# Will this change to a Trainium2 kernel pass its check?

The kernel runs 3 model parts in a row (granite350, mixerl, yuan) on the 8 cores of one Trainium2 chip. It is written with Tile and Bass and kept as a source tree under src/, which a build step joins into one file. The check builds it, runs it in the instruction-level simulator with the race detector on, and compares the outputs with a reference. The source before the change passes.

## The change

~~~diff
--- a/src/granite350/front.py
+++ b/src/granite350/front.py
@@ -55,7 +55,7 @@
     for h in range(2):
         S.pe.wait(S.dve, flipped[h])
         done = accumulate(S, nc, ar.bank(2)[:, 0:256], [(m.hT[:, i, :], w[:, i, :]) for i in range(4 * h, 4 * h + 4)], first=h == 0, last=h == 1)
-    warm.keep(S, nc, k, 5, 14)
+    warm.keep(S, nc, k, 5, 22)
     S.dve.wait(S.pe, done)
     S.dve.wait(S.pool, r1)
     a, b = m.rope_a[:, 0:256], m.rope_b[:, 0:256]
--- a/src/granite350/mlp.py
+++ b/src/granite350/mlp.py
@@ -103,7 +103,7 @@
 def output(S, nc, k, e):
     m, own = k.g, rows(e, True)
     k.y0_ready = []
-    for n, (line, eng) in enumerate(((S.dve, nc.vector), (S.pool, nc.gpsimd))):
+    for n, (line, eng) in enumerate(((S.dve, nc.vector), ((S.pool, nc.gpsimd), (S.dve, nc.vector))[e])):
         half = slice(512 * n, 512 * n + 512)
         k.y0_ready.append((line, line.settle(eng.tensor_tensor(m.y0[own, half], m.got[own, half], m.x1[own, half], op=ALU.add))))
         S.leave(line, m.y0, m.got, m.x1)
--- a/src/granite350/order.py
+++ b/src/granite350/order.py
@@ -19,7 +19,8 @@
         query.run(S, nc, k)
     for out, src in ((g.kall, g.kr), (g.vall, g.v)):
         ex.send(out[:], src[:], **rows_to_all)
-    k.stream.batch("w_o1", gains[1], rows, *own, "w_down1", sent=(g.kr, g.v))
+    k.stream.batch("w_q1", sent=(g.kr,))
+    k.stream.batch("w_o1", gains[1], rows, *own, "w_down1", sent=(g.v,))
     with k.beats.section("granite_own") as S:
         attention.run(S, nc, k)
         mixout.run(S, nc, k)
--- a/src/mixerl/channels.py
+++ b/src/mixerl/channels.py
@@ -3,29 +3,30 @@
 from src.common.types import ACT, BF, F32
 from src.mixerl import config as C
 from src.yuan import fold as yuan_fold
-NORM_BANKS = (4, 5, 4)
+NORM_BANKS = (6, 7, 0)
 def factors(S, nc, k):
     m, c = k.m, k.consts
     for j in range(C.TILES):
         last = nc.vector.bn_aggr(m.small[:, 16 * j : 16 * j + 2], m.x2full[:, :, 384 + 12 * j : 396 + 12 * j].bitcast(F32))
     came = S.dve.mark(last)
     S.pe.wait(S.dve, came)
-    warm.keep(S, nc, k, 7, 12)
+    warm.keep(S, nc, k, 5, 12)
     S.pool.wait(S.dve, came)
     var = m.small[:, 0 : 16 * C.TILES].rearrange("p (j s) -> p j s", s=16)[:, :, 1]
     S.dve.wait(S.pool, norms.rsqrt(S, nc, var, var, 1.0, C.EPS, c.half[:].broadcast_to((128, C.TILES))))
-def norm(S, nc, k, tiles):
-    m, c, ar = k.m, k.consts, k.arena
-    for j in tiles:
-        src = m.x2full[:, :, 128 * j : 128 * j + 128]
-        h = S.dve.mark(norms.apply(nc, m.hj[j][:].rearrange("p (c f) -> p c f", c=8), src, m.small[:, 16 * j : 16 * j + 2]))
-        S.pe.wait(S.dve, h)
-        out = ar.bank(NORM_BANKS[j]).bitcast(BF)
-        cols = m.hj[j][:].rearrange("p (q i) -> p i q", i=8)
-        t = transpose.blocks(S, nc, c.ident, [out[:, 128 * i : 128 * i + 128] for i in range(8)], [cols[:, i, :] for i in range(8)])
-        line, copy = ((S.act, nc.scalar.copy), (S.dve, nc.vector.tensor_copy))[j > 0]
-        line.wait(S.pe, t)
-        k.hT_ready[j] = (line, line.mark(copy(m.hT[:, :, 128 * j : 128 * j + 128], out.rearrange("p (i t) -> p i t", i=8))))
+def apply(S, nc, k, j):
+    m = k.m
+    src = m.x2full[:, :, 128 * j : 128 * j + 128]
+    return S.dve.mark(norms.apply(nc, m.hj[j][:].rearrange("p (c f) -> p c f", c=8), src, m.small[:, 16 * j : 16 * j + 2]))
+def turn(S, nc, k, j, normed):
+    m, c = k.m, k.consts
+    S.pe.wait(S.dve, normed)
+    out = k.arena.bank(NORM_BANKS[j]).bitcast(BF)
+    cols = m.hj[j][:].rearrange("p (q i) -> p i q", i=8)
+    t = transpose.blocks(S, nc, c.ident, [out[:, 128 * i : 128 * i + 128] for i in range(8)], [cols[:, i, :] for i in range(8)])
+    line, copy = ((S.act, nc.scalar.copy), (S.dve, nc.vector.tensor_copy))[j > 0]
+    line.wait(S.pe, t)
+    k.hT_ready[j] = (line, line.mark(copy(m.hT[:, :, 128 * j : 128 * j + 128], out.rearrange("p (i t) -> p i t", i=8))))
 def up(S, nc, k, group):
     m, ar = k.m, k.arena
     w = k.stream.tiles["m_up"]
@@ -57,24 +58,27 @@
     k.hT_ready = {}
     scaled = yuan_fold.scale(S, nc, k, 3)
     factors(S, nc, k)
-    norm(S, nc, k, C.FIRST)
+    for j in C.FIRST:
+        turn(S, nc, k, j, apply(S, nc, k, j))
+    normed = apply(S, nc, k, 2)
     S.dve.wait(S.act, scaled)
     yuan_fold.add(S, nc, k, 3)
     up(S, nc, k, C.FIRST)
+    S.pe.wait(S.act, k.gelu_done[0])
+    turn(S, nc, k, 2, normed)
     for j in C.FIRST:
         down(S, nc, k, j)
     k.gelu_done = []
-    S.leave(S.pe, m.hT, c.ident, c.zeros, k.stream.tiles["m_up"], *ar.pairs[0:2], *m.hj[0:2])
+    S.leave(S.pe, m.hT, c.ident, c.zeros, k.stream.tiles["m_up"], *ar.pairs[0:2], *m.hj)
     S.leave(S.act, m.hT, m.gc, m.b_up, *ar.pairs[0:2])
-    S.leave(S.dve, m.x2full, m.hT, m.small, *ar.pairs[0:2], *m.hj[0:2])
+    S.leave(S.dve, m.x2full, m.hT, m.small, *ar.pairs[0:2], *m.hj)
     S.leave(S.pool, m.small, c.half)
 def last(S, nc, k):
-    m, c, ar = k.m, k.consts, k.arena
-    norm(S, nc, k, C.LAST)
+    m, ar = k.m, k.arena
+    k.hT_ready = {j: (S.act, 0) for j in C.LAST}
     up(S, nc, k, C.LAST)
     k.gelu_done = []
     nc.scalar.preload_act_table(ACT.Silu)
-    S.leave(S.pe, m.hT, m.gc, c.ident, k.stream.tiles["m_up"], *ar.pairs[0:3], m.hj[2])
+    S.leave(S.pe, m.hT, m.gc, k.stream.tiles["m_up"], *ar.pairs[0:2])
     S.leave(S.act, m.gc, m.b_up, *ar.pairs[0:2])
-    S.leave(S.dve, m.x2full, m.hT, m.small, m.hj[2], ar.pairs[2])
 
--- a/src/mixerl/order.py
+++ b/src/mixerl/order.py
@@ -25,8 +25,10 @@
     with section("granite_late_down") as S:
         mlp.late_down(S, nc, k)
     yuan_fold.section(k, 2, 3)
+    with section("yuan_pad") as S:
+        yuan_hidden.pad_weights(S, nc, k)
     ex.pair(g.got[mlp.rows(mlp.LATE, True), :], g.part[mlp.rows(mlp.LATE, False), :])
-    warm.waiting(k, 6, 12)
+    warm.waiting(k, 5, 12)
     k.stream.batch("y_in6", sent=(m.x2b,))
     with section("mixer_channels") as S:
         channels.first(S, nc, k)
@@ -35,19 +37,17 @@
     k.stream.batch("y_in7", sent=m.part[0:2])
     with section("mixer_last") as S:
         channels.last(S, nc, k)
-    yuan_fold.section(k, 4, 5)
-    warm.waiting(k, 7, 8)
+    with section("granite_late_output") as S:
+        mlp.output(S, nc, k, mlp.LATE)
     with section("mixer_output") as S:
         output.first(S, nc, k)
     ex.gather_rows(m.y1[0], m.y1o[0])
-    with section("yuan_pad") as S:
-        yuan_hidden.pad_weights(S, nc, k)
     k.stream.batch("y_down2", sent=m.y1o[0:1])
     with section("mixer_down2") as S:
         channels.down(S, nc, k, 2)
     ex.scatter(m.got[2], m.part[2])
-    yuan_fold.section(k, 5, 8)
-    with section("granite_late_output") as S:
-        mlp.output(S, nc, k, mlp.LATE)
-    warm.waiting(k, 7, 20)
+    with section("yuan_fold7") as S:
+        yuan_fold.on_pool(S, nc, k, 7)
+    yuan_fold.section(k, 4, 7)
+    warm.waiting(k, 7, 16)
 
--- a/src/yuan/fold.py
+++ b/src/yuan/fold.py
@@ -15,6 +15,12 @@
     w, first, second = _halves(k, i)
     S.dve.mark(nc.vector.scalar_tensor_tensor(first, first, k.g_y[:, i : i + 1], second, op0=ALU.mult, op1=ALU.add))
     S.leave(S.dve, w, k.consts.cols)
+def on_pool(S, nc, k, i):
+    w, first, second = _halves(k, i)
+    S.pool.settle(nc.gpsimd.tensor_scalar(second, second, k.g_y[:, 8 + i : 9 + i], None, op0=ALU.mult))
+    S.pool.settle(nc.gpsimd.tensor_scalar(first, first, k.g_y[:, i : i + 1], None, op0=ALU.mult))
+    S.pool.mark(nc.gpsimd.tensor_tensor(first, first, second, op=ALU.add))
+    S.leave(S.pool, w, k.consts.cols)
 def section(k, a, b, scaled=False):
     with k.beats.section(f"yuan_fold{a}") as S:
         for i in range(a, b):
--- a/src/yuan/plan.py
+++ b/src/yuan/plan.py
@@ -37,5 +37,5 @@
         for q in range(2):
             a, n = C.HID[2 * i + q]
             parts.append((w["w_down"][a : a + n, :], lambda t, q=q, n=n: t[0:n, q, :]))
-        stream.add(f"y_down{i}", [128, 2, C.DIM], parts, slot=(11, 12, 10)[i])
+        stream.add(f"y_down{i}", [128, 2, C.DIM], parts, slot=(11, 10, 12)[i])
 
~~~

## Review

The change moves several pieces of work at once: the transpose of token tile 2, a pool fold, slots of y_down, and the late output. The first question is which files src/ holds and how they are named, so that the memory and order of each piece can be located.

~~~text
$ wc -l src/*
    1 src/NAME
  206 src/build.py
   41 src/common/arena.py
   50 src/common/consts.py
   42 src/common/exchange.py
    5 src/common/matmul.py
   22 src/common/norms.py
    7 src/common/reduce.py
   38 src/common/section.py
   34 src/common/stream.py
    4 src/common/transpose.py
    5 src/common/types.py
   11 src/common/warm.py
   52 src/granite350/attention.py
    7 src/granite350/config.py
   70 src/granite350/front.py
   24 src/granite350/keys.py
   64 src/granite350/mixout.py
  109 src/granite350/mlp.py
   38 src/granite350/order.py
   67 src/granite350/plan.py
   56 src/granite350/probs.py
   52 src/granite350/query.py
   13 src/granite350/rope.py
   28 src/granite350/scores.py
   11 src/main.py
   79 src/mixerl/channels.py
    5 src/mixerl/config.py
   20 src/mixerl/fold.py
   10 src/mixerl/hand.py
   52 src/mixerl/order.py
   17 src/mixerl/output.py
   39 src/mixerl/plan.py
   35 src/mixerl/tokens.py
   19 src/results.py
   12 src/schedule.py
   46 src/setup.py
    5 src/yuan/config.py
   21 src/yuan/fold.py
   73 src/yuan/hidden.py
   34 src/yuan/norm.py
   24 src/yuan/order.py
    8 src/yuan/output.py
   40 src/yuan/plan.py
 1596 total
~~~

The listing shows 1596 lines in src/, with src/common/stream.py at 34 lines and src/common/section.py at 38 holding likely the weight streaming and the section scaffolding. This look asks how stream.batch, its sent argument and its slots are ordered.

~~~text
$ cat -n src/common/stream.py | sed -n '1,34p'
1	from src.common.arena import SLOT, SLOTS
2	from src.common.types import BF
3	RINGS = 16
4	class Stream:
5	    def __init__(self, arena, tc):
6	        self.tc, self.nc, self.arena, self.n, self.batches = tc, tc.nc, arena, 0, 0
7	        self.sems = [tc.alloc_semaphore(f"ring{i}") for i in range(RINGS)]
8	        self.plan, self.tiles = [], {}
9	    def add(self, name, shape, parts, slot=None):
10	        self.plan.append((name, shape, parts, len(self.plan) % SLOTS if slot is None else slot))
11	    def batch(self, *items, sent=()):
12	        self.batches += 1
13	        done = {}
14	        with self.tc.tile_critical(name=f"stream{self.batches}", done=done):
15	            if sent:
16	                self.nc.sync.clobber_nop([self.nc.sync.lower_ap(b[:]) for b in sent])
17	            for item in items:
18	                for eng, tile, sem, copies in self._upto(item) if isinstance(item, str) else [item]:
19	                    for out, src in copies:
20	                        eng.dma_start(out=out, in_=src).then_inc(sem, 16)
21	                    done.setdefault((sem, 16 * len(copies)), []).extend([tile[:], *(b[:] for b in sent)])
22	                    sent = ()
23	    def place(self, n):
24	        name, shape, parts, slot = self.plan[n]
25	        if name not in self.tiles:
26	            self.tiles[name] = self.arena.place(name, shape, BF, SLOT * slot)
27	        return self.tiles[name]
28	    def _upto(self, last):
29	        name = None
30	        while name != last:
31	            name, shape, parts, slot = self.plan[self.n]
32	            tile = self.place(self.n)
33	            yield self.nc.sync, tile, self.sems[self.n % RINGS], [(part(tile), src) for src, part in parts]
34	            self.n += 1
~~~

The listing names src/common/section.py with 38 lines, read here beside the stream file. This look asks how S.leave, mark, settle and wait are built, and what a section tells Tile about the tiles it uses.

~~~text
$ cat -n src/common/section.py | sed -n '1,38p'
1	class Line:
2	    def __init__(self, eng, sem):
3	        self.eng, self.sem, self.n, self.met = eng, sem, 0, {}
4	    def mark(self, inst):
5	        inst.then_inc(self.sem, 1)
6	        self.n += 1
7	        return self.n
8	    def settle(self, inst):
9	        self.wait(self, self.mark(inst))
10	        return self.n
11	    def wait(self, line, n):
12	        if n > self.met.get(line, 0):
13	            self.eng.wait_ge(line.sem, n)
14	            self.met[line] = n
15	class Section:
16	    def __init__(self, tc, sems, name):
17	        self.tc, self.name, self.done = tc, name, {}
18	        nc = tc.nc
19	        self.pe, self.act, self.dve, self.pool = (Line(e, s) for e, s in zip((nc.tensor, nc.scalar, nc.vector, nc.gpsimd), sems))
20	    def __enter__(self):
21	        self.body = self.tc.tile_critical(name=self.name, done=self.done)
22	        self.body.__enter__()
23	        return self
24	    def __exit__(self, *exc):
25	        for line in (self.pe, self.act, self.dve, self.pool):
26	            if line.n:
27	                self.done.setdefault((line.sem, line.n), [])
28	        return self.body.__exit__(*exc)
29	    def leave(self, line, *tensors):
30	        if line.n:
31	            self.done.setdefault((line.sem, line.n), []).extend(t[:] for t in tensors)
32	class Beats:
33	    def __init__(self, tc):
34	        self.tc, self.k = tc, 0
35	        self.sets = [[tc.alloc_semaphore(f"{e}{i}") for e in ("pe", "act", "dve", "pool")] for i in range(2)]
36	    def section(self, name):
37	        self.k += 1
38	        return Section(self.tc, self.sets[self.k % 2], name)
~~~

stream.py shows that batch walks the plan in order up to the named item and that sent tiles are released with the first tile loaded only. The question here is what src/granite350/plan.py lists for slots and in which order w_q1 and w_o1 stand.

~~~text
$ cat -n src/granite350/plan.py | sed -n '1,67p'
1	from types import SimpleNamespace
2	from src.common.arena import RECV
3	from src.common.types import BF, F32
4	ORDER = "(h p k) -> p h k"
5	def tensors(ar):
6	    def at(cell, name, shape, dtype=BF, at=0):
7	        return ar.cell(cell, "g_" + name, shape, dtype, at)
8	    return SimpleNamespace(
9	        x=at("x", "x", [128, 1024]),
10	        y0=at("y0", "y0", [128, 1024]),
11	        hT=at("hT", "hT", [128, 8, 128]),
12	        rope_a=at("rope_a", "rope_a", [128, 1024], F32),
13	        rope_b=at("rope_b", "rope_b", [128, 1024], F32),
14	        kr=at("kr", "kr", [128, 256]),
15	        v=at("v", "v", [128, 256]),
16	        qr=at("qr", "qr", [128, 1024]),
17	        vx=at("vx", "vx", [128, 8, 4, 65]),
18	        kT=at("kT", "kT", [128, 4, 8, 128]),
19	        kTp=ar.place("g_kTp", [128, 4, 6, 128], BF, RECV + 36928),
20	        qT=at("qT", "qT", [128, 4, 8, 4, 16]),
21	        p=[at("p", f"p{i}", [128, 512], at=1024 * i) for i in range(4)],
22	        mixT=at("mixT", "mixT", [128, 2, 4, 128]),
23	        mixN=at("mixN", "mixN", [128, 2, 4, 2, 64]),
24	        small=at("small", "small", [128, 64], F32),
25	        mrow=at("small", "mrow", [128, 16], at=256),
26	        junk0=at("mixT", "junk0", [128, 1024]),
27	        x1=at("rope_a", "x1", [128, 1024], F32),
28	        hidT=at("rope_b", "hidT", [128, 4, 4, 128]),
29	        x1b=at("qr", "x1b", [128, 1024]),
30	        xs=[at(cell, f"xs{e}", [128, 8, 64]) for e, cell in enumerate(("xo", "part"))],
31	        xr=[ar.place(f"g_xr{e}", [128, 8, 64], BF, RECV + 28736 + 1024 * e) for e in range(2)],
32	        xT=[at("hT", "xT0", [128, 8, 128]), at("qT", "xT1", [128, 8, 128], at=2048)],
33	        got=ar.place("g_got", [128, 1024], BF, RECV),
34	        fr=ar.place("g_fr", [128, 1], F32, RECV + 30784),
35	        fo=at("small2", "fo", [128, 1], F32, 448),
36	        sg=[at("p", f"sg{i}", [128, 512], F32, 2048 * i) for i in range(2)],
37	        hid=[at("mixN", f"hid{i}", [128, 512], at=1024 * i) for i in range(2)],
38	        junk=at("qT", "junk", [128, 1024]),
39	        part=at("xs", "part", [128, 1024]),
40	        kall=ar.place("g_kall", [128, 8, 256], BF, RECV),
41	        vall=ar.place("g_vall", [128, 8, 256], BF, RECV + 4096),
42	    )
43	def tile(x, t):
44	    return x.rearrange("p (h c k) -> p h k c", h=2, k=4)[:, t // 4, t % 4, :]
45	def loads(stream, w):
46	    def rows(name, h, cols=slice(0, 1024)):
47	        return w[name].rearrange("(h p k) n -> p h k n", h=2, k=4)[:, h, :, cols]
48	    def narrow(name):
49	        part = (w[name].rearrange("(h p k) n -> p h (k n)", h=2, k=4), lambda t: t[:].rearrange("p (h k) n -> p h (k n)", h=2))
50	        stream.add(name, [128, 8, 256], [part])
51	    def queries(n):
52	        parts = [(rows("w_q", h, slice(512 * n, 512 * n + 512)), lambda t, h=h: t[:, 4 * h : 4 * h + 4, :]) for h in range(2)]
53	        stream.add(f"w_q{n}", [128, 8, 512], parts)
54	    narrow("w_k")
55	    queries(0)
56	    narrow("w_v")
57	    queries(1)
58	    wo = w["w_o"].rearrange("(kp kv g e) n -> kp kv e g n", kp=2, kv=2, g=4)
59	    for kp in range(2):
60	        stream.add(f"w_o{kp}", [128, 4, 1024], [(wo[kp, kv], lambda t, kv=kv: t[64 * kv : 64 * kv + 64]) for kv in range(2)])
61	    for name in ("w_gate", "w_up"):
62	        for h in range(2):
63	            stream.add(f"{name}{h}", [128, 4, 1024], [(rows(name, h), lambda t: t[:])])
64	def loads_down(stream, w):
65	    down = w["w_down"].rearrange("(f p k) n -> f p k n", f=2, k=4)
66	    for f in range(2):
67	        stream.add(f"w_down{f}", [128, 4, 1024], [(down[f], lambda t: t[:])])
~~~

section.py shows two alternating semaphore sets and a done table with the last count of each engine line. It also shows that a wait on count 0 emits nothing, because met starts at 0, which matters for the new hT_ready entries. The question here is which PSUM banks, tiles and waits src/mixerl/channels.py uses before the change.

~~~text
$ cat -n src/mixerl/channels.py | sed -n '1,79p'
1	from src.common import norms, transpose, warm
2	from src.common.matmul import accumulate
3	from src.common.types import ACT, BF, F32
4	from src.mixerl import config as C
5	from src.yuan import fold as yuan_fold
6	NORM_BANKS = (4, 5, 4)
7	def factors(S, nc, k):
8	    m, c = k.m, k.consts
9	    for j in range(C.TILES):
10	        last = nc.vector.bn_aggr(m.small[:, 16 * j : 16 * j + 2], m.x2full[:, :, 384 + 12 * j : 396 + 12 * j].bitcast(F32))
11	    came = S.dve.mark(last)
12	    S.pe.wait(S.dve, came)
13	    warm.keep(S, nc, k, 7, 12)
14	    S.pool.wait(S.dve, came)
15	    var = m.small[:, 0 : 16 * C.TILES].rearrange("p (j s) -> p j s", s=16)[:, :, 1]
16	    S.dve.wait(S.pool, norms.rsqrt(S, nc, var, var, 1.0, C.EPS, c.half[:].broadcast_to((128, C.TILES))))
17	def norm(S, nc, k, tiles):
18	    m, c, ar = k.m, k.consts, k.arena
19	    for j in tiles:
20	        src = m.x2full[:, :, 128 * j : 128 * j + 128]
21	        h = S.dve.mark(norms.apply(nc, m.hj[j][:].rearrange("p (c f) -> p c f", c=8), src, m.small[:, 16 * j : 16 * j + 2]))
22	        S.pe.wait(S.dve, h)
23	        out = ar.bank(NORM_BANKS[j]).bitcast(BF)
24	        cols = m.hj[j][:].rearrange("p (q i) -> p i q", i=8)
25	        t = transpose.blocks(S, nc, c.ident, [out[:, 128 * i : 128 * i + 128] for i in range(8)], [cols[:, i, :] for i in range(8)])
26	        line, copy = ((S.act, nc.scalar.copy), (S.dve, nc.vector.tensor_copy))[j > 0]
27	        line.wait(S.pe, t)
28	        k.hT_ready[j] = (line, line.mark(copy(m.hT[:, :, 128 * j : 128 * j + 128], out.rearrange("p (i t) -> p i t", i=8))))
29	def up(S, nc, k, group):
30	    m, ar = k.m, k.arena
31	    w = k.stream.tiles["m_up"]
32	    for j in group:
33	        S.pe.wait(*k.hT_ready[j])
34	    cols = slice(128 * group[0], 128 * group[-1] + 128)
35	    k.gelu_done = []
36	    for n in range(4):
37	        out = ar.bank(n)[:, 0 : 128 * len(group)]
38	        t = accumulate(S, nc, out, [(w[:, i, 128 * n : 128 * n + 128], m.hT[:, i, cols]) for i in range(8)])
39	        S.act.wait(S.pe, t)
40	        k.gelu_done.append(S.act.mark(nc.scalar.activation(m.gc[:, n, cols], out, ACT.Gelu_apprx_tanh, bias=m.b_up[:, n : n + 1])))
41	def down(S, nc, k, j):
42	    m, ar = k.m, k.arena
43	    w = k.stream.tiles["m_down"]
44	    for mark in k.gelu_done:
45	        S.pe.wait(S.act, mark)
46	    for n in range(2):
47	        out = ar.bank(4 + 2 * (j % 2) + n)
48	        t = accumulate(S, nc, out, [(m.gc[:, q, 128 * j : 128 * j + 128], w[:, q, 512 * n : 512 * n + 512]) for q in range(4)])
49	        line, copy = ((S.act, nc.scalar.copy), (S.dve, nc.vector.tensor_copy))[n]
50	        line.wait(S.pe, t)
51	        line.mark(copy(m.part[j][:, 4 * n : 4 * n + 4, :], out.rearrange("p (c f) -> p c f", c=4)))
52	    S.leave(S.pe, m.gc, w, ar.pairs[2 + j % 2])
53	    S.leave(S.act, m.part[j], ar.pairs[2 + j % 2])
54	    S.leave(S.dve, m.part[j], ar.pairs[2 + j % 2])
55	def first(S, nc, k):
56	    m, c, ar = k.m, k.consts, k.arena
57	    k.hT_ready = {}
58	    scaled = yuan_fold.scale(S, nc, k, 3)
59	    factors(S, nc, k)
60	    norm(S, nc, k, C.FIRST)
61	    S.dve.wait(S.act, scaled)
62	    yuan_fold.add(S, nc, k, 3)
63	    up(S, nc, k, C.FIRST)
64	    for j in C.FIRST:
65	        down(S, nc, k, j)
66	    k.gelu_done = []
67	    S.leave(S.pe, m.hT, c.ident, c.zeros, k.stream.tiles["m_up"], *ar.pairs[0:2], *m.hj[0:2])
68	    S.leave(S.act, m.hT, m.gc, m.b_up, *ar.pairs[0:2])
69	    S.leave(S.dve, m.x2full, m.hT, m.small, *ar.pairs[0:2], *m.hj[0:2])
70	    S.leave(S.pool, m.small, c.half)
71	def last(S, nc, k):
72	    m, c, ar = k.m, k.consts, k.arena
73	    norm(S, nc, k, C.LAST)
74	    up(S, nc, k, C.LAST)
75	    k.gelu_done = []
76	    nc.scalar.preload_act_table(ACT.Silu)
77	    S.leave(S.pe, m.hT, m.gc, c.ident, k.stream.tiles["m_up"], *ar.pairs[0:3], m.hj[2])
78	    S.leave(S.act, m.gc, m.b_up, *ar.pairs[0:2])
79	    S.leave(S.dve, m.x2full, m.hT, m.small, m.hj[2], ar.pairs[2])
~~~

section.py leaves tile placement open, since it holds engine lines, sections with their done tables, and the semaphore sets. The question here is how src/common/arena.py lays out banks, pairs and slots in bytes, so that overlaps of NORM_BANKS 6, 7 and 0 with the pairs can be computed.

~~~text
$ cat -n src/common/arena.py | sed -n '1,41p'
1	from src.common.types import F32, U8
2	SLOT, SLOTS = 8192, 13
3	RING, CONST, RECV, WORK = 0, 106496, 110592, 163328
4	END = 212832
5	CELLS = dict(
6	    x=2048, y0=2048, hT=2048, rope_a=4096, rope_b=4096, kr=512, v=512, qr=2048, vx=4160, kT=8192, qT=4096, p=4096,
7	    mixT=2048, mixN=2048, small=512, small2=512, xs=2080, xo=2080, part=2048,
8	)
9	class Arena:
10	    def __init__(self, nc, stack):
11	        self.nc = nc
12	        self.base = -(-nc.sbuf_base // 32) * 32
13	        stack.enter_context(nc.sbuf_tensor("arena", [128, END], U8))
14	        at, self.cells = WORK, {}
15	        for name, size in CELLS.items():
16	            self.cells[name] = (at, at + size)
17	            at += size
18	        assert at <= END, at
19	        self.pairs = [nc.alloc_psum_tensor(f"pair{i}", [128, 1024], F32) for i in range(4)]
20	    def place(self, name, shape, dtype, offset):
21	        return self.nc.alloc_sbuf_tensor_at(name, list(shape), dtype, offset=self.base + offset)
22	    def cell(self, cell, name, shape, dtype, at=0, wide=False):
23	        a, b = self.cells[cell]
24	        size = 4 if dtype == F32 else 2
25	        for d in shape[1:]:
26	            size *= d
27	        assert wide or a + at + size <= b, (name, at, size)
28	        return self.place(name, shape, dtype, a + at)
29	    def bank(self, i):
30	        return self.pairs[i // 2][:, 512 * (i % 2) : 512 * (i % 2) + 512]
31	class Region:
32	    def __init__(self, arena, start, end):
33	        self.arena, self.at, self.end = arena, start, end
34	    def __call__(self, name, shape, dtype, size):
35	        n = size
36	        for d in shape[1:]:
37	            n *= d
38	        t = self.arena.place(name, shape, dtype, self.at)
39	        self.at += -(-n // 32) * 32
40	        assert self.at <= self.end, (name, self.at, self.end)
41	        return t
~~~

The diff of channels.py and the listing of arena.py show bank 0 now used by up and by tile 2's transpose, with PE waiting on gelu_done[0]. Four hazards open: hj[2] bytes, banks, slots 10 and 12, semaphore sets. The question is what src/mixerl/plan.py places at each offset.

~~~text
$ cat -n src/mixerl/plan.py | sed -n '1,39p'
1	from types import SimpleNamespace
2	from src.common.arena import RECV
3	from src.common.types import BF, F32
4	def tensors(ar):
5	    def at(cell, name, shape, dtype=BF, at=0, wide=False):
6	        return ar.cell(cell, "m_" + name, shape, dtype, at, wide)
7	    def recv(at, name, shape):
8	        return ar.place("m_" + name, shape, BF, RECV + at)
9	    return SimpleNamespace(
10	        hn=at("x", "hn", [128, 1024]),
11	        hj=[at("kT", f"hj{i}", [128, 1024], at=2048 * i) for i in range(3)],
12	        hT=at("qT", "hT", [128, 8, 384], wide=True),
13	        gc=at("vx", "gc", [128, 4, 384]),
14	        x2b=at("vx", "x2b", [128, 420], at=3072),
15	        part=[at("rope_b", "part0", [128, 8, 128]), at("rope_b", "part1", [128, 8, 128], at=2048), at("hT", "part2", [128, 8, 128])],
16	        gt=at("mixT", "gt", [128, 4, 128]),
17	        h=at("mixT", "h", [128, 3, 128], at=1024),
18	        x2=at("part", "x2", [128, 3, 128], F32),
19	        y1o=[at("kr", "y1o0", [128, 2, 128]), at("v", "y1o1", [128, 128])],
20	        small=at("small2", "small", [128, 64], F32),
21	        b_up=at("small2", "b_up", [128, 4], F32, 256),
22	        xt=recv(8192, "xt", [128, 3, 128]),
23	        ht=recv(8960, "ht", [128, 3, 128]),
24	        x2full=recv(9728, "x2full", [128, 8, 420]),
25	        got=[recv(16448 + 2048 * j, f"got{j}", [128, 8, 128]) for j in range(3)],
26	        y1=[recv(22592, "y1a", [128, 8, 2, 128]), recv(26688, "y1b", [128, 8, 128])],
27	    )
28	def loads(stream, w, *names):
29	    tok = [
30	        (w["w_tu0"].rearrange("(k p) n -> p k n", p=128), lambda t: t[:, 0:1536].rearrange("p (k n) -> p k n", k=3)),
31	        (w["w_td0"].rearrange("(k p) n -> p k n", p=128), lambda t: t[:, 1536:3072].rearrange("p (k n) -> p k n", k=4)),
32	    ]
33	    every = {
34	        "m_tok": ([128, 3072], tok),
35	        "m_up": ([128, 8, 512], [(w["w_c0up"].rearrange("(p k) n -> p k n", p=128), lambda t: t[:])]),
36	        "m_down": ([128, 4, 1024], [(w["w_c0down"].rearrange("(k p) n -> p k n", p=128), lambda t: t[:])]),
37	    }
38	    for name in names:
39	        stream.add(name, *every[name])
~~~

The diff of yuan/plan.py shows the fixed slots of y_down. The question is in which order src/setup.py adds the loads.

~~~text
$ cat -n src/setup.py | sed -n '1,46p'
1	from types import SimpleNamespace
2	from src.common.arena import CONST, RECV, Arena, Region
3	from src.common.consts import Consts
4	from src.common.exchange import Exchange
5	from src.common.section import Beats
6	from src.common.stream import Stream
7	from src.common.types import BF
8	from src.granite350 import config as granite_config
9	from src.granite350 import plan as granite_plan
10	from src.mixerl import plan as mixer_plan
11	from src.yuan import plan as yuan_plan
12	def build(tc, ins, stack):
13	    nc = tc.nc
14	    k = SimpleNamespace(nc=nc)
15	    k.arena = ar = Arena(nc, stack)
16	    k.w = {n.removeprefix("granite350_"): v for n, v in ins.items() if n.startswith("granite350_")}
17	    mw = {n.removeprefix("mixerl_"): v for n, v in ins.items() if n.startswith("mixerl_")}
18	    yw = {n.removeprefix("yuan_"): v for n, v in ins.items() if n.startswith("yuan_")}
19	    k.g, k.m, k.y = granite_plan.tensors(ar), mixer_plan.tensors(ar), yuan_plan.tensors(ar)
20	    region = Region(ar, CONST, RECV)
21	    k.consts = c = Consts(region, granite_config.BIG)
22	    k.cos, k.sin = region("cos", [128, 32], BF, 2), region("sin", [128, 32], BF, 2)
23	    k.g_t, k.b_t, k.b_dn = (region(n, [128, 128], BF, 2) for n in ("g_t", "b_t", "b_dn"))
24	    k.b_c16 = region("b_c16", [128, 8], BF, 2)
25	    k.rows = {"g_t": (k.g_t, mw["g_t0"]), "b_t": (k.b_t, mw["b_t0"]), "b_dn": (k.b_dn, mw["b_c0down"])}
26	    k.g_a, k.g_m = (c.gain(k.w[n], granite_plan.ORDER) for n in ("g_a", "g_m"))
27	    k.g_c, k.b_c = (c.gain(mw[n], "(p k) -> p k") for n in ("g_c0", "b_c0"))
28	    k.b_tu, k.b_td, k.b_up, k.g_y = (c.turned(v) for v in (mw["b_tu0"], mw["b_td0"], mw["b_c0up"], yw["g_m"]))
29	    k.ss1, k.r1, k.ss2, k.r2 = (k.g.small[:, i : i + 1] for i in range(4))
30	    k.stream = Stream(ar, tc)
31	    granite_plan.loads(k.stream, k.w)
32	    mixer_plan.loads(k.stream, mw, "m_up")
33	    granite_plan.loads_down(k.stream, k.w)
34	    yuan_plan.loads_in(k.stream, yw, range(0, 2))
35	    mixer_plan.loads(k.stream, mw, "m_tok")
36	    yuan_plan.loads_in(k.stream, yw, range(2, 4))
37	    mixer_plan.loads(k.stream, mw, "m_down")
38	    yuan_plan.loads_in(k.stream, yw, range(4, 8))
39	    yuan_plan.loads_down(k.stream, yw)
40	    k.beats = Beats(tc)
41	    k.sems = {n: tc.alloc_semaphore(f"in_{n}") for n in ("x", "cos", "sin", "gains", "late", "rows", *k.rows)}
42	    g, m, y = k.g, k.m, k.y
43	    buffers = [g.kall, g.vall, *g.xr, g.fr, g.got, m.xt, m.ht, m.x2full, *m.got, *m.y1, *y.got, y.y0, *y.y2]
44	    stack.enter_context(tc.manual_schedule())
45	    k.ex = Exchange(tc, stack, buffers, 26)
46	    return k
~~~

The diff of mixerl/order.py shows late_down before the pair exchange and mlp.output called for LATE after mixer_last. The question is what the source of mlp.py waits on and leaves for m.got, m.x1, m.y0 and y0_ready.

~~~text
$ cat -n src/granite350/mlp.py | sed -n '55,109p'
55	        w = k.stream.tiles[f"w_down{f}"]
56	        if ready[f]:
57	            S.pe.wait(*ready[f])
58	        pairs = [(k.g.hidT[:, 2 * e + f, i, :], w[:, i, 512 * n : 512 * n + 512]) for i in range(4)]
59	        mark = accumulate(S, nc, k.arena.bank(BANKS["down"][n]), pairs, first=f == 0, last=f == 1)
60	    return mark
61	def evacuate(S, nc, k, e, n, mark):
62	    m, half, bank = k.g, slice(512 * n, 512 * n + 512), k.arena.bank(BANKS["down"][n])
63	    own, other = rows(e, True), rows(e, False)
64	    S.act.wait(S.pe, mark)
65	    S.act.mark(nc.scalar.activation(m.part[other, half], bank[other, :], ACT.Copy, scale=C.RESIDUAL))
66	    S.dve.wait(S.pe, mark)
67	    S.dve.mark(nc.vector.scalar_tensor_tensor(m.x1[own, half], bank[own, :], C.RESIDUAL, m.x1[own, half], op0=ALU.mult, op1=ALU.add))
68	def early(S, nc, k, fills):
69	    m, ar = k.g, k.arena
70	    ready = [S.dve.mark(nc.vector.tensor_copy(m.xT[0][:, 4 * h : 4 * h + 4, 64:128], m.xr[0][:, 4 * h : 4 * h + 4, :])) for h in range(2)]
71	    fills[0]()
72	    factors(S, nc, k)
73	    S.act.mark(nc.scalar.copy(m.xT[1][:, :, 0:64], m.xr[1][:]))
74	    S.leave(S.act, m.xT[1], m.xr[1])
75	    marks = products(S, nc, k, EARLY, "w_gate", ready)
76	    S.act.wait(S.dve, k.factors_ready)
77	    gated = gate(S, nc, k, EARLY, marks)
78	    fills[1]()
79	    hid = up(S, nc, k, EARLY, products(S, nc, k, EARLY, "w_up"), gated)
80	    ready = [flip(S, nc, k, EARLY, n, hid[n], line, copy) for n, (line, copy) in enumerate(((S.act, nc.scalar.copy), (S.dve, nc.vector.tensor_copy)))]
81	    for n in range(2):
82	        evacuate(S, nc, k, EARLY, n, down(S, nc, k, EARLY, n, ready))
83	    S.leave(S.pe, m.hidT, *m.hid, k.consts.ident, *[k.stream.tiles[f"w_down{h}"] for h in range(2)], *ar.pairs)
84	    S.leave(S.dve, m.xT[0], m.xr[0], m.x1, m.hidT, *m.hid, *m.sg, m.small, *ar.pairs)
85	    S.leave(S.act, m.part, m.hidT, m.small, *ar.pairs)
86	def late_gate(S, nc, k):
87	    gate(S, nc, k, LATE, products(S, nc, k, LATE, "w_gate"))
88	def late_up(S, nc, k):
89	    m, ar = k.g, k.arena
90	    hid = up(S, nc, k, LATE, products(S, nc, k, LATE, "w_up"), (0, 0))
91	    for n in range(2):
92	        flip(S, nc, k, LATE, n, hid[n], S.act, nc.scalar.copy)
93	    S.leave(S.pe, *m.hid, k.consts.ident, ar.pairs[2])
94	    S.leave(S.dve, *m.hid, *m.sg, m.small, ar.pairs[1])
95	    S.leave(S.act, m.hidT, ar.pairs[2])
96	def late_down(S, nc, k):
97	    m, ar = k.g, k.arena
98	    for n in range(2):
99	        evacuate(S, nc, k, LATE, n, down(S, nc, k, LATE, n))
100	    S.leave(S.pe, m.hidT, *[k.stream.tiles[f"w_down{h}"] for h in range(2)], ar.pairs[3])
101	    S.leave(S.act, m.part, ar.pairs[3])
102	    S.leave(S.dve, m.x1, ar.pairs[3])
103	def output(S, nc, k, e):
104	    m, own = k.g, rows(e, True)
105	    k.y0_ready = []
106	    for n, (line, eng) in enumerate(((S.dve, nc.vector), (S.pool, nc.gpsimd))):
107	        half = slice(512 * n, 512 * n + 512)
108	        k.y0_ready.append((line, line.settle(eng.tensor_tensor(m.y0[own, half], m.got[own, half], m.x1[own, half], op=ALU.add))))
109	        S.leave(line, m.y0, m.got, m.x1)
~~~

The diff of mixerl/order.py shows yuan_hidden.pad_weights moved from after mixer_output to before mixer_channels. The question is which tile, slot and engine pad_weights in src/yuan/hidden.py writes, and what the hidden sections read later.

~~~text
$ cat -n src/yuan/hidden.py | sed -n '1,73p'
1	from src.common.matmul import accumulate
2	from src.common.types import ACT, ALU
3	from src.results import blank
4	from src.yuan import config as C
5	from src.yuan import norm
6	RING = (0, 1, 3)
7	def run(S, nc, k):
8	    m, ar = k.y, k.arena
9	    k.hid_done, marks = [], []
10	    w = [k.stream.tiles[f"y_in{i}"] for i in range(8)]
11	    for mark in k.yT_ready:
12	        S.pe.wait(*mark)
13	    def product(b, q):
14	        a, n = C.HID[b]
15	        if b >= 3:
16	            S.pe.wait(S.dve, k.hid_done[b - 3])
17	        out = ar.bank(2 * RING[b % 3] + q)[0:n, 0:256]
18	        marks.append(accumulate(S, nc, out, [(w[i][:, q, a : a + n], m.yT[:, i, :]) for i in range(8)]))
19	    pad_units(S, nc, k)
20	    S.dve.wait(S.pool, S.pool.n)
21	    blank(S, nc, *m.y2)
22	    for b, q in ((0, 0), (0, 1), (1, 0)):
23	        product(b, q)
24	    norm.factors(S, nc, k)
25	    product(1, 1)
26	    for q in range(2):
27	        product(2, q)
28	    S.dve.wait(S.act, k.rb_ready)
29	    for b, (a, n) in enumerate(C.HID):
30	        gate, up = (ar.bank(2 * RING[b % 3] + q)[0:n, 0:256] for q in range(2))
31	        tg, tu, sg = (x[b % 2][0:n, :] for x in (m.tg, m.tu, m.sg))
32	        S.dve.wait(S.pe, marks[2 * b])
33	        S.act.wait(S.dve, S.dve.mark(nc.vector.tensor_tensor(tg, gate, m.rb[0:n, :], op=ALU.mult)))
34	        s = S.act.mark(nc.scalar.activation(sg, tg, ACT.Silu))
35	        S.dve.wait(S.pe, marks[2 * b + 1])
36	        S.dve.settle(nc.vector.tensor_tensor(tu, up, m.rb[0:n, :], op=ALU.mult))
37	        S.dve.wait(S.act, s)
38	        k.hid_done.append(S.dve.mark(nc.vector.tensor_tensor(m.hid[0:n, b, :], tu, sg, op=ALU.mult)))
39	        if b + 3 < len(C.HID):
40	            for q in range(2):
41	                product(b + 3, q)
42	    pairs = [ar.pairs[i] for i in RING]
43	    S.leave(S.pe, m.yT, *w, *pairs)
44	    S.leave(S.act, *m.sg, *m.tg)
45	    S.leave(S.dve, m.rb, m.hid, *m.tg, *m.tu, *m.sg, *pairs)
46	def down(S, nc, k, t, h, first=False):
47	    m, ar = k.y, k.arena
48	    last = len(C.HID) - 1
49	    for n, q in enumerate((2 * h, 2 * h + 1)):
50	        bank = ar.bank(4 * (1 - t) + q)
51	        for b in range(last + 1):
52	            w = k.stream.tiles[f"y_down{b // 2}"]
53	            if first:
54	                S.pe.wait(S.dve, k.hid_done[b])
55	            inst = nc.tensor.matmul(bank, lhsT=m.hid[:, b, 128 * t : 128 * t + 128], rhs=w[:, b % 2, 512 * q : 512 * q + 512], start=b == 0, stop=b == last)
56	        line, copy = ((S.act, nc.scalar.copy), (S.dve, nc.vector.tensor_copy))[n]
57	        line.wait(S.pe, S.pe.mark(inst))
58	        line.mark(copy(m.part[2 * t + h][:, 512 * n : 512 * n + 512], bank))
59	    pair = ar.pairs[2 * (1 - t) + h]
60	    S.leave(S.pe, m.hid, *[k.stream.tiles[f"y_down{i}"] for i in range(3)], pair)
61	    S.leave(S.act, m.part[2 * t + h], pair)
62	    S.leave(S.dve, m.part[2 * t + h], pair)
63	def pad_weights(S, nc, k):
64	    w = k.stream.place(len(k.stream.plan) - 1)
65	    _zeros(S, nc, w[:, 1, :])
66	    S.leave(S.pool, w)
67	def pad_units(S, nc, k):
68	    _zeros(S, nc, k.y.hid[:, 5, :])
69	    S.leave(S.pool, k.y.hid)
70	def _zeros(S, nc, rows):
71	    S.pool.wait(S.pool, S.pool.n)
72	    for a, b in ((32, 64), (64, 128)):
73	        S.pool.settle(nc.gpsimd.memset(rows[a:b], 0.0))
~~~

Plan lines place hj[2] at kT 4096, apart from hj[0] and hj[1]; w_q1 is index 3; slot 12 holds w_down1, slot 10 m_up. Open: semaphore reuse across shifted sections, y0_ready counts, pool support. Where do the pages describe tile_critical and its done table?

~~~text
$ grep -rnE 'tile_critical|clobber_nop' docs
(library or docs, not printed)
~~~

The page grep pointed to 02-tile.md lines 118 to 180. How does done= order reused semaphores and unlisted accesses there?

~~~text
$ cat -n docs/trainium-docs/programming-models/02-tile.md | sed -n '112,188p'
(library or docs, not printed)
~~~

The Tile page says that, with done=, an instruction in the body is held until earlier work on its tensors is done, and that a tile listed at several counts finishes when all are reached. The legality of on_pool's tensor_scalar with a column on GpSimd stays open with small weight, and transpose.py and norms.apply were not opened.

## Verdict

1. The change moves tile 2's normalisation and transpose into mixer_channels, and moves the padding, late output and folds; it swaps two y_down slots and splits a batch.
2. PSUM: tile 2 uses bank 0 after PE waits on gelu_done[0]. Banks 6 and 7 are read by ACT and DVE copies that up waits on before down(1) writes them. Bank 5's warm matmuls precede down(0) on PE.
3. mixer_last's count 0 emits no wait (section.py 12), but first lists m.hT at its last DVE count, so Tile orders the read. plan.py 11 keeps the three hj tiles apart; first now lists them all.
4. Slots: y_down2 enters slot 12 after w_down1, which late_down leaves on PE; y_down1 enters slot 10 after m_up, left by mixer_last. At a section's edges Tile orders accesses to alloc_sbuf_tensor_at placements that share bytes under different names. pad_weights lists its tile before the DMA.
5. w_q1 is plan index 3; kr and v are each listed in the split batches.
6. Late output runs twice on DVE, settled and listed at both counts.
7. The pool fold settles its two multiplies, marks its add and lists w and cols; one more bf16 rounding is likely tolerated. Sections count semaphores from entry, so shifted parity is harmless.
8. Open: the GpSimd column scalar's legality, and transpose.py and norms.apply unread. Largest risk is bank 0, which step 2 orders.

Forecast: passes.

## The check

~~~text
tile_stack_granite350_mixerl_yuan.py: 42 modules, 1444 lines
Relative error of output 0 in the simulator: 1.542e-03
Relative error of output 1 in the simulator: 3.785e-03
Relative error of output 2 in the simulator: 4.904e-03
1 passed
~~~

## What the pass rests on

The check passed, with relative errors of 1.542e-03, 3.785e-03 and 4.904e-03, so those orders raised no error. The guard of bank 0 is PE's wait on gelu_done[0]. The question is how the pages say the race detector judges order: by semaphores or by simulated time?

~~~text
$ grep -rnE '[Rr]ace detect|RaceCondition|race_detect' docs
(library or docs, not printed)
~~~

The passing run confirms the verdict but does not show which guard carries it. The question here is the exact text around the gelu_done[0] wait in the changed channels.py, and whether another wait of PE on ACT stands between up and turn.

~~~text
$ cat -n src/mixerl/channels.py | sed -n '18,84p'
18	    m = k.m
19	    src = m.x2full[:, :, 128 * j : 128 * j + 128]
20	    return S.dve.mark(norms.apply(nc, m.hj[j][:].rearrange("p (c f) -> p c f", c=8), src, m.small[:, 16 * j : 16 * j + 2]))
21	def turn(S, nc, k, j, normed):
22	    m, c = k.m, k.consts
23	    S.pe.wait(S.dve, normed)
24	    out = k.arena.bank(NORM_BANKS[j]).bitcast(BF)
25	    cols = m.hj[j][:].rearrange("p (q i) -> p i q", i=8)
26	    t = transpose.blocks(S, nc, c.ident, [out[:, 128 * i : 128 * i + 128] for i in range(8)], [cols[:, i, :] for i in range(8)])
27	    line, copy = ((S.act, nc.scalar.copy), (S.dve, nc.vector.tensor_copy))[j > 0]
28	    line.wait(S.pe, t)
29	    k.hT_ready[j] = (line, line.mark(copy(m.hT[:, :, 128 * j : 128 * j + 128], out.rearrange("p (i t) -> p i t", i=8))))
30	def up(S, nc, k, group):
31	    m, ar = k.m, k.arena
32	    w = k.stream.tiles["m_up"]
33	    for j in group:
34	        S.pe.wait(*k.hT_ready[j])
35	    cols = slice(128 * group[0], 128 * group[-1] + 128)
36	    k.gelu_done = []
37	    for n in range(4):
38	        out = ar.bank(n)[:, 0 : 128 * len(group)]
39	        t = accumulate(S, nc, out, [(w[:, i, 128 * n : 128 * n + 128], m.hT[:, i, cols]) for i in range(8)])
40	        S.act.wait(S.pe, t)
41	        k.gelu_done.append(S.act.mark(nc.scalar.activation(m.gc[:, n, cols], out, ACT.Gelu_apprx_tanh, bias=m.b_up[:, n : n + 1])))
42	def down(S, nc, k, j):
43	    m, ar = k.m, k.arena
44	    w = k.stream.tiles["m_down"]
45	    for mark in k.gelu_done:
46	        S.pe.wait(S.act, mark)
47	    for n in range(2):
48	        out = ar.bank(4 + 2 * (j % 2) + n)
49	        t = accumulate(S, nc, out, [(m.gc[:, q, 128 * j : 128 * j + 128], w[:, q, 512 * n : 512 * n + 512]) for q in range(4)])
50	        line, copy = ((S.act, nc.scalar.copy), (S.dve, nc.vector.tensor_copy))[n]
51	        line.wait(S.pe, t)
52	        line.mark(copy(m.part[j][:, 4 * n : 4 * n + 4, :], out.rearrange("p (c f) -> p c f", c=4)))
53	    S.leave(S.pe, m.gc, w, ar.pairs[2 + j % 2])
54	    S.leave(S.act, m.part[j], ar.pairs[2 + j % 2])
55	    S.leave(S.dve, m.part[j], ar.pairs[2 + j % 2])
56	def first(S, nc, k):
57	    m, c, ar = k.m, k.consts, k.arena
58	    k.hT_ready = {}
59	    scaled = yuan_fold.scale(S, nc, k, 3)
60	    factors(S, nc, k)
61	    for j in C.FIRST:
62	        turn(S, nc, k, j, apply(S, nc, k, j))
63	    normed = apply(S, nc, k, 2)
64	    S.dve.wait(S.act, scaled)
65	    yuan_fold.add(S, nc, k, 3)
66	    up(S, nc, k, C.FIRST)
67	    S.pe.wait(S.act, k.gelu_done[0])
68	    turn(S, nc, k, 2, normed)
69	    for j in C.FIRST:
70	        down(S, nc, k, j)
71	    k.gelu_done = []
72	    S.leave(S.pe, m.hT, c.ident, c.zeros, k.stream.tiles["m_up"], *ar.pairs[0:2], *m.hj)
73	    S.leave(S.act, m.hT, m.gc, m.b_up, *ar.pairs[0:2])
74	    S.leave(S.dve, m.x2full, m.hT, m.small, *ar.pairs[0:2], *m.hj)
75	    S.leave(S.pool, m.small, c.half)
76	def last(S, nc, k):
77	    m, ar = k.m, k.arena
78	    k.hT_ready = {j: (S.act, 0) for j in C.LAST}
79	    up(S, nc, k, C.LAST)
80	    k.gelu_done = []
81	    nc.scalar.preload_act_table(ACT.Silu)
82	    S.leave(S.pe, m.hT, m.gc, k.stream.tiles["m_up"], *ar.pairs[0:2])
83	    S.leave(S.act, m.gc, m.b_up, *ar.pairs[0:2])
~~~

The verdict left src/common/transpose.py unread. The question is which waits and marks transpose.blocks issues, so that removing the gelu_done[0] wait leaves nothing else ordering bank 0.

~~~text
$ cat -n src/common/transpose.py | sed -n '1,4p'
1	def blocks(S, nc, ident, out, sources):
2	    for o, s in zip(out, sources):
3	        last = nc.tensor.transpose(o, s, ident[:])
4	    return S.pe.mark(last)
~~~

transpose.py issues transposes and one mark, with no wait of its own, and channels.py line 67 is the one PE wait on ACT between up and turn in first. The PSUM page says the race detector reports unordered accesses of two engines to the same bank and 32-partition quadrant, even where their bytes differ. Does the check fail on bank 0 when line 67 is taken away?

Line 67 of src/mixerl/channels.py makes PE wait until ACT has finished the first gelu, which reads bank 0, before turn writes tile 2's transposes into bank 0. turn itself waits on DVE for normed, marked before up, and transpose.py adds no wait; the other waits on gelu marks come in down, after the transposes. Without line 67 the ACT read and the PE write of bank 0 have no order between them, so the race detector should report the pair.

~~~diff
--- a/src/mixerl/channels.py
+++ b/src/mixerl/channels.py
@@ -64,7 +64,6 @@
     S.dve.wait(S.act, scaled)
     yuan_fold.add(S, nc, k, 3)
     up(S, nc, k, C.FIRST)
-    S.pe.wait(S.act, k.gelu_done[0])
     turn(S, nc, k, 2, normed)
     for j in C.FIRST:
         down(S, nc, k, j)
~~~

The build passes; the run stops with a race detector error on PSUM bank 0 (pair0), RaceCondition or PsumBankConflict, between a PE transpose from transpose.py line 3 and the ACT gelu of channels.py line 41.

~~~text
tile_stack_granite350_mixerl_yuan.py: 42 modules, 1443 lines
E   concourse.bass_interp.WorkerRaceCondition: Worker process crashed during simulation: 1 (exit code 1), 2 (exit code 1), 3 (exit code 1), 4 (exit code 1), 6 (exit code 1), 7 (exit code 1), 8 (exit code 1)
E   Worker 1 raised bass_rust.PsumBankConflict: PSUM bank conflict (core 0): PE WRITE(pair0) and the earlier Activation READ(pair0) both use PSUM bank 0, partitions 0-31, and nothing orders them: the earlier instruction is Activation instruction #63 and engine PE is only synchronized with Activation instructions through #62. Two engines may not access one 2048-byte PSUM bank within the same 32-partition quadrant at the same time, reads included and whether or not their bytes overlap (here partitions 0-127 on Activation and 0-127 on PE): the bank is one single-ported RAM per partition and the hardware does not arbitrate. On trn2 the NEFF runs to completion and NRT reports TRAINIUM_NC_ERROR_TYPE_PSUM_COLLISION (NRT_EXEC_COMPLETED_WITH_ERR, code 1004), a colliding read can return corrupted data and a colliding Activation or DVE write is mostly dropped; measured for every pairing of a PE write, an Activation read or write and a DVE read or write in one block, clean across quadrants and across banks. Order the two with a semaphore wait, or put them on different banks. (neuron-cc's schedul
E   Prior Instruction I-2141 : ACT Activation wait:S[ring15]>=32 out=[dt.bfloat16@timed_kernel/m_gc_140_set:[[1536, 128], [1, 256]]] in=[dt.float32@pair0_set:[[1024, 128], [1, 256]], dt.float32@timed_kernel/m_b_up_151_set:[[4, 128], [1, 1]], 1, 0] func=ActivationFunctionType.Gelu_apprx_tanh  update:S[act1]++1 layer=timed_kernel
E   Current Instruction I-2173 :  PE Matmult wait:S[dve1]>=61 out=[dt.bfloat16@pair0_set:[[2048, 128], [1, 128]]] in=[dt.bfloat16@timed_kernel/ident_190_set:[[128, 128], [1, 128]], dt.bfloat16@timed_kernel/m_hj2_138_set:[[1024, 128], [8, 128]]] start_tensor_calc=True stop_tensor_calc=True is_transpose=True tile_size=(128, 128) tile_position=(0, 0)  layer=timed_kernel
E   Prior READ AP: PhysicalAccessPattern(ap=[[1024, 128], [1, 256]], offset=0, dtype=dt.float32, dynamic_ap_info=None, memref='pair0', memsetref='pair0_set', shape_register=None, bass_ap=None)
E   Current WRITE AP: PhysicalAccessPattern(ap=[[2048, 128], [1, 128]], offset=0, dtype=dt.bfloat16, dynamic_ap_info=None, memref='pair0', memsetref='pair0_set', shape_register=None, bass_ap=None)
E   Prior Instruction Traceback:
E     File "test_sim_stack_granite350_mixerl_yuan.py", line 1161, in test_tile_stack_granite350_mixerl_yuan
E       _rtest()
E     File "test_sim_stack_granite350_mixerl_yuan.py", line 867, in test_tile_stack_granite350_mixerl_yuan
E       _ret = tile_stack_granite350_mixerl_yuan_kernel(tc, ins, outs)
E     File "src/main.py:11, in tile_stack_granite350_mixerl_yuan_kernel
E       schedule__run(tc, ins, outs)
E     File "src/schedule.py:10, in schedule__run
E       mixerl_order__run(k)
E     File "src/mixerl/order.py:34, in mixerl_order__run
E       mixerl_channels__first(S, nc, k)
E     File "src/mixerl/channels.py:66, in mixerl_channels__first
E       mixerl_channels__up(S, nc, k, mixerl_config__FIRST)
E     File "src/mixerl/channels.py:41, in mixerl_channels__up
E       k.gelu_done.append(S.act.mark(nc.scalar.activation(m.gc[:, n, cols], out, common_types__ACT.Gelu_apprx_tanh, bias=m.b_up[:, n : n + 1])))
E   Current Instruction Traceback:
E     File "test_sim_stack_granite350_mixerl_yuan.py", line 1161, in test_tile_stack_granite350_mixerl_yuan
E       _rtest()
E     File "test_sim_stack_granite350_mixerl_yuan.py", line 867, in test_tile_stack_granite350_mixerl_yuan
E       _ret = tile_stack_granite350_mixerl_yuan_kernel(tc, ins, outs)
E     File "src/main.py:11, in tile_stack_granite350_mixerl_yuan_kernel
E       schedule__run(tc, ins, outs)
E     File "src/schedule.py:10, in schedule__run
E       mixerl_order__run(k)
E     File "src/mixerl/order.py:34, in mixerl_order__run
E       mixerl_channels__first(S, nc, k)
E     File "src/mixerl/channels.py:67, in mixerl_channels__first
E       mixerl_channels__turn(S, nc, k, 2, normed)
E     File "src/mixerl/channels.py:26, in mixerl_channels__turn
E       t = common_transpose__blocks(S, nc, c.ident, [out[:, 128 * i : 128 * i + 128] for i in range(8)], [cols[:, i, :] for i in range(8)])
E     File "src/common/transpose.py:3, in common_transpose__blocks
E       last = nc.tensor.transpose(o, s, ident[:])
E   (The other workers' errors are in this exception's `raised`, and on stderr.)
1 failed
~~~

## Why

In src/mixerl/channels.py the change puts tile 2's transposes into PSUM bank 0 (pair0), which the first gelu of up reads on ACT. Line 67 makes PE wait on gelu_done[0] between the two. With it the check passed; with that line alone removed, worker 1 raised PsumBankConflict: the ACT read was instruction #63, and PE was synchronized with ACT only through #62. The runs do not isolate the other parts of the change, among them the swapped y_down slots, the earlier padding, the split w_q1 batch, the late output on DVE and the pool fold. Within mixer_channels, PE's reuse of a bank that ACT had read held with a PE wait on ACT's mark ahead of the write, and failed on bank 0 when that wait was removed.

Read before the verdict: src/common/stream.py:1-34, src/common/section.py:1-38, src/granite350/plan.py:1-67, src/mixerl/channels.py:1-79, src/common/arena.py:1-41, src/mixerl/plan.py:1-39, src/setup.py:1-46, src/granite350/mlp.py:55-109, src/yuan/hidden.py:1-73, docs/trainium-docs/programming-models/02-tile.md:112-188.
